# Will this change to a Trainium2 kernel pass its check?

The kernel runs 3 model parts in a row (sana, mpt1b, qwenmoe) on the 8 cores of one Trainium2 chip. It is written with Tile and Bass and kept as a source tree under src/, which a build step joins into one file. The check builds it, runs it in the instruction-level simulator with the race detector on, and compares the outputs with a reference. The source before the change passes.

## The change

~~~diff
--- a/src/mpt1b/out.py
+++ b/src/mpt1b/out.py
@@ -1,7 +1,7 @@
 from src.common import rank0
 from src.common.base import ALU, BF16, F32, P
 from src.common.stream import DESCRIPTOR
-from src.mpt1b.config import COLS, SLOTS
+from src.mpt1b.config import COLS
 from src.mpt1b.mlp import received
 def reduce(kn, s):
     acc, got = kn.psum("aux", [P, COLS], F32), received(kn, s)
@@ -11,9 +11,9 @@
     kn.nc.vector.tensor_tensor(out=y[:], in0=kn["m_x2", s][:], in1=acc[:], op=ALU.add)
 def rows(kn, s):
     return kn["g1"][:, s, 0:16, :].rearrange("p k t -> p (k t)")
-def send_rows(kn):
-    parts = [(lambda r, s=s: rows(kn, s)[:, COLS * r : COLS * (r + 1)], kn["y1", s][:]) for s in range(SLOTS)]
-    rank0.send(kn, parts, [rows(kn, s) for s in range(SLOTS)])
+def send_rows(kn, slots):
+    parts = [(lambda r, s=s: rows(kn, s)[:, COLS * r : COLS * (r + 1)], kn["y1", s][:]) for s in slots]
+    rank0.send(kn, parts, [rows(kn, s) for s in slots])
 def store(kn, s):
     kn.nc.sync.dma_start(out=kn.outs[1][s * P : (s + 1) * P, :], in_=rows(kn, s), max_dma_last_dim=DESCRIPTOR)
 
--- a/src/schedule.py
+++ b/src/schedule.py
@@ -81,6 +81,7 @@
     accs, ps = {0: mpt_qkv.begin(kn, 0)}, {}
     kn.stream.hold("m_begin", 0)
     kn.stream.load(mpt_loads.output(kn) + mpt_loads.up(kn))
+    kn.stream.later(mpt_loads.down(kn))
     qk = {0: mpt_qkv.finish(kn, 0, accs[0])}
     attend.slope_rows(kn)
     for s in range(3):
@@ -88,29 +89,32 @@
             accs[s + 1] = mpt_qkv.begin(kn, s + 1)
         mpt_qkv.turn_qk(kn, s, qk[s])
         ps[s] = [attend.scores(kn, s, h) for h in range(2)]
+        if s == 0:
+            oproj.project_out(kn, 3)
+            kn.stream.drip("o", 3, count=2)
+        if s == 1:
+            up.send_normal(kn, 3, up.second_norm(kn, 3))
         if s < 2:
             qk[s + 1] = mpt_qkv.finish(kn, s + 1, accs[s + 1])
             attend.send_mix(kn, s, ps[s])
-        if s == 0:
-            oproj.project_out(kn, 3)
-        if s == 1:
-            up.send_normal(kn, 3, up.second_norm(kn, 3))
+    hidden = up.up(kn, 3)
+    kn.stream.drip("up", 3)
+    attend.send_mix(kn, 2, ps[2])
     mpt_oproj.project(kn, 0)
-    attend.send_mix(kn, 2, ps[2])
-    hidden = up.up(kn, 3)
-    for s in range(1, 3):
-        mpt_oproj.project(kn, s)
+    up.send_hidden(kn, 3, hidden)
+    mpt_oproj.project(kn, 1)
+    kn.stream.drip("m_o", 1, count=2)
+    mpt_oproj.project(kn, 2)
     norms.send_normal(kn, "m_h2", 0, norms.second(kn, 0))
-    up.send_hidden(kn, 3, hidden)
+    down.down(kn, 3)
     for s in range(1, 3):
         norms.send_normal(kn, "m_h2", s, norms.second(kn, s))
+    kn.stream.drip("down", 3, count=3)
     hs = {0: mpt_mlp.up(kn, 0)}
     kn.stream.hold("m_up", 0, 0)
-    kn.stream.load(mpt_loads.down(kn))
     kn.stream.load(keys.load(kn, i) for i in range(4))
     kn.stream.load(q_loads.small(kn))
     kn.stream.load(q_loads.qkv(kn))
-    down.down(kn, 3)
     down.send_rows(kn)
     hs[1] = mpt_mlp.up(kn, 1)
     mpt_mlp.turn_hidden(kn, 0, hs[0])
@@ -136,18 +140,20 @@
     mpt_mlp.turn_hidden(kn, 2, hidden)
     q_qkv.rotate(kn)
     q_attend.new_score(kn)
-    mpt_mlp.down(kn, 2)
     q_qkv.masked(kn)
     out.reduce(kn, 1)
+    mpt_mlp.down(kn, 2)
+    out.send_rows(kn, (0, 1))
     scores = q_attend.scores(kn)
     q_attend.softmax(kn, scores)
+    q_attend.values(kn)
+    q_oproj.project(kn)
+    for s in range(2):
+        out.store(kn, s)
     out.reduce(kn, 2)
-    q_attend.values(kn)
-    out.send_rows(kn)
-    q_oproj.project(kn)
-    for s in range(3):
-        out.store(kn, s)
+    out.send_rows(kn, (2,))
     q_oproj.finish(kn)
+    out.store(kn, 2)
 def run(kn):
     with kn.tc.manual_schedule():
         head(kn)
~~~

## Review

The change reorders calls in src/schedule.py and splits send_rows in src/mpt1b/out.py. Which file defines later, drip, hold and load, and where is rank0.send defined?

~~~text
$ grep -rnE 'def (later|drip|hold|load|send|psum|take|__getitem__|__setitem__)\b' src
src/qwenmoe/keys.py:8:def load(kn, i):
src/sana/ln1.py:7:def load(kn, s):
src/common/rank0.py:8:def send(kn, parts, buffers):
src/common/arena.py:19:    def psum(self, tag, shape, dtype):
src/common/stream.py:13:    def load(self, pieces, queue=None):
src/common/stream.py:25:    def hold(self, *event):
src/common/stream.py:27:    def later(self, pieces):
src/common/stream.py:29:    def drip(self, *event, count=1):
src/common/stream.py:40:    def __getitem__(self, k):
src/common/order.py:3:def hold(kn, engine, event, reason):
src/common/columns.py:6:def send(kn, key, dst, cols, tail=0, spread=0):
src/common/exchange.py:17:    def send(self, key, dst, src, pattern, sizes=None, spread="repeat"):
src/common/kernel.py:16:    def __getitem__(self, name):
src/build.py:158:def load(name):
~~~

The search pointed to src/common/stream.py for load, hold, later and drip, and to src/common/rank0.py line 8 for send. How does src/common/arena.py place tiles, and what does it do when a new tile overlaps an older one?

~~~text
$ cat -n src/common/arena.py | sed -n '1,70p'
1	import concourse.bass as bass
2	from src.common.base import width
3	BANK = 2048
4	class Arena:
5	    def __init__(self, tc, stack, regions, places, banks):
6	        self.start, at = {}, 0
7	        for name, size in regions.items():
8	            self.start[name], at = (at, size), at + size
9	        self.places, self.banks = places, banks
10	        self.sbuf = stack.enter_context(tc.sbuf_pool(name="arena", bufs=1))
11	        self.bank = stack.enter_context(tc.tile_pool(name="banks", bufs=1, space=bass.MemoryType.PSUM))
12	    def tile(self, name, shape, dtype, part=None, at=0):
13	        region, offset, bufs = self.places[name]
14	        start, size = self.start[region]
15	        slot = -(-width(shape, dtype) // 32) * 32
16	        assert offset + at + bufs * slot <= size, f"{name}: {offset + at} + {bufs} x {slot} bytes in {region} of {size}"
17	        tag = name if part is None else f"{name}_{part}"
18	        return self.sbuf.tile(shape, dtype, name=tag, tag=tag, bufs=bufs, offset=start + offset + at)
19	    def psum(self, tag, shape, dtype):
20	        first, bufs = self.banks[tag]
21	        assert width(shape, dtype) <= BANK, f"{tag}: {shape} is more than a bank"
22	        return self.bank.tile(shape, dtype, name=tag, tag=tag, bufs=bufs, offset=first * BANK)
~~~

The arena gives each name a region, an offset and a slot count from places, and each PSUM tag a first bank from banks; overlap handling is left to the pool of the library. Which file holds the regions, places and banks tables?

~~~text
$ grep -rnE 'Arena\(|REGIONS|PLACES|BANKS|regions|places|banks' src
src/mpt1b/plan.py:2:PLACES = {
src/main.py:19:        kn = Kernel(tc, ins, outs, Arena(tc, stack, memory.REGIONS, memory.PLACES, memory.BANKS))
src/qwenmoe/plan.py:2:PLACES = {
src/sana/plan.py:3:PLACES = {
src/common/arena.py:5:    def __init__(self, tc, stack, regions, places, banks):
src/common/arena.py:7:        for name, size in regions.items():
src/common/arena.py:9:        self.places, self.banks = places, banks
src/common/arena.py:11:        self.bank = stack.enter_context(tc.tile_pool(name="banks", bufs=1, space=bass.MemoryType.PSUM))
src/common/arena.py:13:        region, offset, bufs = self.places[name]
src/common/arena.py:20:        first, bufs = self.banks[tag]
src/memory.py:1:from src.mpt1b.plan import PLACES as MPT1B
src/memory.py:2:from src.qwenmoe.plan import PLACES as QWENMOE
src/memory.py:3:from src.sana.plan import PLACES as SANA
src/memory.py:4:REGIONS = {
src/memory.py:27:PLACES = COMMON | SANA | MPT1B | QWENMOE
src/memory.py:28:BANKS = {"acc": (0, 4), "tp": (4, 2), "aux": (6, 2)}
~~~

The tables are in src/memory.py, with PLACES merged from COMMON, src/mpt1b/plan.py, src/sana/plan.py and src/qwenmoe/plan.py. Which region and offset does the mpt1b table give to the tiles of that layer?

~~~text
$ cat -n src/mpt1b/plan.py | sed -n '1,60p'
1	ROWS = 16 * 256 * 2
2	PLACES = {
3	    "mpt1b_q": ("r3", 0, 1), "mpt1b_k": ("r3", ROWS, 1), "mpt1b_v": ("r3", 2 * ROWS, 1), "mpt1b_o": ("r4", 0, 1),
4	    "mpt_up": ("r1", 0, 1), "mpt_down": ("r2", 0, 1),
5	    "m_qk": ("b", 0, 2), "m_v": ("b", 2048, 1), "m_kt": ("b", 3584, 1), "m_qt": ("b", 5120, 3), "m_p": ("b", 6656, 4), "m_pt": ("b", 9728, 2),
6	    "m_hid": ("b", 0, 2), "m_hid_t": ("b", 4096, 2), "m_part": ("r4", 0, 2),
7	    "m_x2": ("c", 0, 1), "y1": ("b", 9728, 3), "m_rows": ("kt", 4096, 2), "m_cols": ("kt", 5120, 5),
8	    "slope": ("con", 1952, 1), "slope_row": ("con", 1984, 1), "place": ("con", 2496, 1),
9	    "m_max": ("con", 3264, 4), "m_sum": ("con", 3392, 4), "m_rstd": ("con", 3520, 6), "gains": ("d", 1152, 1),
10	}
~~~

src/common/rank0.py line 8 holds the send that the change now uses twice for out. Which semaphores does src/common/exchange.py use for the sends?

~~~text
$ cat -n src/common/exchange.py | sed -n '1,80p'
1	from collections import deque
2	from src.common.base import GROUPS
3	DEPTH = 4
4	class Exchange:
5	    def __init__(self, kn, stack, sets, shared):
6	        self.cc = stack.enter_context(kn.tc.collective(replica_groups=GROUPS, sems=sets + DEPTH + 1, shared_outs=shared))
7	        self.free, self.ring = list(self.cc.sems[DEPTH + 1 :]), deque(self.cc.sems[:DEPTH])
8	        self.direct = self.cc.sems[DEPTH]
9	        self.sets, self.leaving = {}, deque()
10	        self.sent = kn.nc.gpsimd.remote_dma_broadcast_local_sem_inc
11	    def open(self, key):
12	        self.settle(DEPTH - 1)
13	        one = self.sets[key] = {"landed": self.free.pop(0), "left": self.ring[0], "due": 0, "sources": []}
14	        self.ring.rotate(-1)
15	        self.leaving.append(one)
16	        return one
17	    def send(self, key, dst, src, pattern, sizes=None, spread="repeat"):
18	        one = self.sets.get(key) or self.open(key)
19	        one["due"] += self.cc.remote_dma_broadcast_einops(
20	            dst, src, remote_sem=one["landed"], local_sem=one["left"], sizes=sizes, **{spread: pattern}
21	        )
22	        one["sources"].append(src)
23	    def arrived(self, key, buffers):
24	        self.cc.wait_inc(self.sets[key]["landed"], self.sets[key]["due"], acquire=buffers)
25	    def settle(self, leave=0):
26	        while len(self.leaving) > leave:
27	            one = self.leaving.popleft()
28	            n = self.sent * len(one["sources"])
29	            self.cc.wait_inc(one["left"], n, acquire_for_writing=one["sources"], block_collective=True)
~~~

One entry leaves ex.free per open. Where is the number sets given, and which calls pop or open?

~~~text
$ grep -rnE 'Exchange\(|Kernel\(|sets|SETS|ex\.(send|open|arrived|settle|free|direct)|rank0\.send|columns\.send|\bsend\(' src
src/mpt1b/mlp.py:22:        kn.ex.settle(2)
src/mpt1b/mlp.py:29:    kn.ex.send(("part", s), got, part[:].rearrange("p (r c) -> p r c", c=COLS), "R p S c -> S p R c", spread="rearrange")
src/mpt1b/mlp.py:30:    kn.ex.arrived(("part", s), [got])
src/mpt1b/attend.py:40:    send(kn, ("m_mix", s), kn["g0"][:, s], mix)
src/mpt1b/out.py:16:    rank0.send(kn, parts, [rows(kn, s) for s in range(SLOTS)])
src/mpt1b/norms.py:16:    send(kn, (key, s), kn["g1"][:, s], turn(kn, h, "m_cols", 2, "act", ways=2), spread=16)
src/main.py:10:SETS = 45
src/main.py:19:        kn = Kernel(tc, ins, outs, Arena(tc, stack, memory.REGIONS, memory.PLACES, memory.BANKS))
src/main.py:27:        kn.ex = Exchange(kn, stack, SETS, [kn[t][:] for t in ("g0", "g1", "stats", "q_ht", ("x", 0), ("x", 1), ("x", 2), ("x", 3))])
src/qwenmoe/norm.py:14:    send(kn, ("q_h", 0), kn["q_ht"], out, spread=16)
src/qwenmoe/oproj.py:15:    rank0.send(kn, [(lambda r: got[SEQS * r : SEQS * (r + 1), :], part)], [got])
src/sana/down.py:20:    rank0.send(kn, parts, [kn["x", s][:] for s in range(4)])
src/sana/mix.py:26:    send(kn, ("mix", s), kn["g0"][:, s], cols, spread=16)
src/sana/up.py:23:    send(kn, ("h2", s), kn["g1"][:, s], turn(kn, h, "cols", 3, "act", ways=2), tail=TAIL, spread=16)
src/sana/up.py:30:    send(kn, ("hid", s), kn["g0"][:, s], turn(kn, h[:, 0:COLS], "cols", 4, "dve", ways=4), spread=HID_P // 8)
src/schedule.py:119:    kn.ex.settle(1)
src/schedule.py:156:        kn.ex.settle()
src/common/norm.py:7:    kn.ex.send(key, dst, st[rows, :], "R p c -> S p R c")
src/common/norm.py:8:    kn.ex.arrived(key, [dst])
src/common/rank0.py:8:def send(kn, parts, buffers):
src/common/rank0.py:10:    landed = ex.free.pop(0)
src/common/rank0.py:16:                dst(rank), src, remote_sem=landed, local_sem=ex.direct,
src/common/rank0.py:20:        ex.cc.wait_inc(ex.direct, sent, acquire_for_writing=[src for _, src in parts], block_collective=True)
src/common/columns.py:6:def send(kn, key, dst, cols, tail=0, spread=0):
src/common/columns.py:11:        kn.ex.send(key, done[0], cols[:, 0:blocks, :], SPREAD, sizes={"q": spread})
src/common/columns.py:14:        kn.ex.send(key, done[0], cols[:, 0:blocks, :], MAIN)
src/common/columns.py:17:        kn.ex.send(key, done[1], cols[0:tail, blocks, :], TAIL, sizes={"a": 2})
src/common/columns.py:18:    kn.ex.arrived(key, done)
src/common/exchange.py:5:    def __init__(self, kn, stack, sets, shared):
src/common/exchange.py:6:        self.cc = stack.enter_context(kn.tc.collective(replica_groups=GROUPS, sems=sets + DEPTH + 1, shared_outs=shared))
src/common/exchange.py:9:        self.sets, self.leaving = {}, deque()
src/common/exchange.py:13:        one = self.sets[key] = {"landed": self.free.pop(0), "left": self.ring[0], "due": 0, "sources": []}
src/common/exchange.py:17:    def send(self, key, dst, src, pattern, sizes=None, spread="repeat"):
src/common/exchange.py:18:        one = self.sets.get(key) or self.open(key)
src/common/exchange.py:24:        self.cc.wait_inc(self.sets[key]["landed"], self.sets[key]["due"], acquire=buffers)
~~~

SETS is 45 at src/main.py line 10, and one entry leaves ex.free per open and per rank0.send. Line 10 of src/common/rank0.py pops ex.free once per send, so a second out send takes one semaphore more. Line 7 of src/common/norm.py opens further keys, and the sole rank0.send lines are three. Where are the calls that reach norm.py's send?

~~~text
$ grep -rnE 'send_stats|norm\.(send|start|share)|send_normal|send_hidden|send_mix|def .*key|for s in range|SLOTS =|LAYERS|ln_stats|\bcollect|gathered\(' src
src/mpt1b/config.py:6:SLOTS = 3
src/mpt1b/attend.py:34:def send_mix(kn, s, ps):
src/mpt1b/out.py:15:    parts = [(lambda r, s=s: rows(kn, s)[:, COLS * r : COLS * (r + 1)], kn["y1", s][:]) for s in range(SLOTS)]
src/mpt1b/out.py:16:    rank0.send(kn, parts, [rows(kn, s) for s in range(SLOTS)])
src/mpt1b/norms.py:9:def center(kn, key, s, x, gain):
src/mpt1b/norms.py:10:    mv, h = norm.gathered(kn, (key, s)), kn.tile("m_rows", [P, COLS], BF16)
src/mpt1b/norms.py:15:def send_normal(kn, key, s, h):
src/mpt1b/oproj.py:6:    for s in range(SLOTS):
src/mpt1b/oproj.py:14:    norm.send_stats(kn, ("m_x2", s), x2)
src/main.py:23:        for s in range(4):
src/qwenmoe/norm.py:6:def send_normal(kn):
src/qwenmoe/norm.py:8:    norm.send_stats(kn, ("q_x", 0), y[:], TOKENS)
src/qwenmoe/norm.py:16:    mv = norm.gathered(kn, ("q_x", 0), SEQS)
src/sana/down.py:13:        norm.send_stats(kn, ("x3", s), x3[:, 0:256])
src/sana/down.py:16:    for s in range(4):
src/sana/down.py:20:    rank0.send(kn, parts, [kn["x", s][:] for s in range(4)])
src/sana/mix.py:25:def send_mix(kn, s, cols):
src/sana/config.py:3:SLOTS = (128, 256, 384, 0)
src/sana/state.py:6:def collect(kn):
src/sana/state.py:10:        for s in range(4):
src/sana/state.py:13:        for s in range(4):
src/sana/up.py:16:    mv, r = norm.gathered(kn, ("x2", s)), kn.tile("rstd", [P, 1], F32)
src/sana/up.py:22:def send_normal(kn, s, h):
src/sana/up.py:29:def send_hidden(kn, s, h):
src/sana/qkv.py:18:def keys_values(kn, slots, turns, between=()):
src/sana/ln1.py:19:    st = kn.tile("ln_stats", [P, PARTS, 6], F32)
src/sana/oproj.py:14:    for s in range(4):
src/sana/oproj.py:21:    norm.send_stats(kn, ("x2", s), x2)
src/schedule.py:20:    xs = [ln1.normal(kn, s) for s in range(2)]
src/schedule.py:43:    state.collect(kn)
src/schedule.py:45:    for s in range(1, 4):
src/schedule.py:48:            mix.send_mix(kn, s - 2, mix.turn_mix(kn, mixes[s - 2]))
src/schedule.py:50:    mix.send_mix(kn, 2, mix.turn_mix(kn, mixes[2]))
src/schedule.py:55:    up.send_normal(kn, 0, up.second_norm(kn, 0))
src/schedule.py:58:    for s in range(1, 3):
src/schedule.py:59:        up.send_normal(kn, s, up.second_norm(kn, s))
src/schedule.py:62:    up.send_hidden(kn, 0, hs[0])
src/schedule.py:65:    up.send_hidden(kn, 1, hs[1])
src/schedule.py:66:    up.send_hidden(kn, 2, hs[2])
src/schedule.py:71:    norms.send_normal(kn, "h1", 0, norms.first(kn, 0))
(65 lines in all)
~~~

Counted terms: 22 columns sets, 11 stats, 3 part and now 4 row sends give 40, under 45. Open: m_qk and m_v in b, now that send_normal(3) precedes finish(2). How large are these mpt1b tiles, and which engine fills them?

~~~text
$ cat -n src/mpt1b/qkv.py | sed -n '1,50p'
1	from src.common import transpose
2	from src.common.base import ALU, BF16, F32, P
3	from src.common.matmul import accumulate
4	from src.mpt1b.config import COLS, HEADS, KT, SCALE, SLOTS
5	def prepare(kn):
6	    kn.keep("m_v", [P, SLOTS, COLS], BF16)
7	    kn.keep("m_kt", [P, HEADS, SLOTS * P], BF16)
8	def begin(kn, s):
9	    accs = [kn.psum("acc", [P, COLS], F32) for _ in range(3)]
10	    kn.kept["event", "m_begin", s] = multiply(kn, s, accs, range(KT // 2))
11	    return accs
12	def multiply(kn, s, accs, ks):
13	    weights = [[kn[f"mpt1b_{n}"][k] for k in ks] for n in "qkv"]
14	    outs = [(a[:], w) for a, w in zip(accs, weights)]
15	    return accumulate(kn, [kn["g1"][:, s, k, :] for k in ks], outs, first=ks[0] == 0, last=ks[-1] == KT - 1)
16	def finish(kn, s, accs):
17	    kn.kept["event", "m_qkv", s] = multiply(kn, s, accs, range(KT // 2, KT))
18	    r, qk = kn["m_rstd", ("x3", s)][:], kn.tile("m_qk", [P, 2 * COLS], BF16)
19	    kn.nc.vector.tensor_scalar(out=qk[:, 0:COLS], in0=accs[0][:], scalar1=r, scalar2=SCALE, op0=ALU.mult, op1=ALU.mult)
20	    kn.evac.scale(qk[:, COLS:], accs[1][:], r, "act")
21	    kn.evac.scale(kn["m_v"][:, s, :], accs[2][:], r, "act")
22	    return qk
23	def turn_qk(kn, s, qk):
24	    ps = transpose.blocks(kn, qk, 4)
25	    qt = kn.keep("m_qt", [P, HEADS, P], BF16, slot=s)
26	    kn.evac.copy(qt[:], ps[:, 0:2, :], "dve")
27	    kn.evac.copy(kn["m_kt"][:, :, s * P : (s + 1) * P], ps[:, 2:4, :], "dve")
~~~

In src/common/columns.py turn makes the cols tile and send hands it to the exchange. What shape has the tile, and which engines write it before the exchange reads it?

~~~text
$ cat -n src/common/columns.py | sed -n '1,45p'
1	from src.common import transpose
2	from src.common.base import BF16, P
3	MAIN = "R p c t -> S p (R c) t"
4	SPREAD = "R (q k) c t -> S (R q) (k c) t"
5	TAIL = "R (p a) t -> S (R p) a t"
6	def send(kn, key, dst, cols, tail=0, spread=0):
7	    blocks = cols.shape[1] - (1 if tail else 0)
8	    if spread:
9	        n = blocks * cols.shape[0]
10	        done = [dst[0 : 8 * spread, 0 : n // spread, :]]
11	        kn.ex.send(key, done[0], cols[:, 0:blocks, :], SPREAD, sizes={"q": spread})
12	    else:
13	        done = [dst[:, 0:16, :]]
14	        kn.ex.send(key, done[0], cols[:, 0:blocks, :], MAIN)
15	    if tail:
16	        done.append(dst[0 : 4 * tail, 16:18, :])
17	        kn.ex.send(key, done[1], cols[0:tail, blocks, :], TAIL, sizes={"a": 2})
18	    kn.ex.arrived(key, done)
19	def turn(kn, rows, name, n, engine=None, ways=1):
20	    ps = transpose.blocks(kn, rows, n, ways=ways)
21	    out = kn.tile(name, list(ps.shape), BF16)
22	    kn.evac.copy(out[:], ps[:], engine)
23	    return out
~~~

The scores and send_mix of src/mpt1b/attend.py stand on both sides of the moved calls. Which tiles in b do they hold across project_out(3) and send_normal(3)?

~~~text
$ cat -n src/mpt1b/attend.py | sed -n '1,60p'
1	from src.common import softmax, transpose
2	from src.common.base import BF16, F32, P
3	from src.common.columns import send
4	from src.mpt1b.config import HEADS, SLOTS
5	ROWS = 33
6	def slope_loads(kn):
7	    slope = kn.keep("slope", [ROWS, HEADS], BF16)
8	    kn.nc.gpsimd.memset(slope[:], 0.0)
9	    return [(slope, [(slope[p : p + 1, :], kn.ins["mpt1b_slope"][:].unsqueeze(0)) for p in (0, 32)])]
10	def prepare(kn):
11	    place = kn.keep("place", [ROWS, SLOTS, P], BF16)
12	    kn.nc.gpsimd.memset(place[:], 0.0)
13	    for p, pattern in ((0, [[0, SLOTS], [1, P]]), (32, [[P, SLOTS], [0, P]])):
14	        kn.nc.gpsimd.iota(place[p : p + 1, :, :], pattern=pattern, base=0, channel_multiplier=0, allow_small_or_imprecise_dtypes=True)
15	def slope_rows(kn):
16	    row = kn.keep("slope_row", [ROWS, HEADS, P], BF16)
17	    kn.nc.vector.tensor_copy(out=row[:], in_=kn["slope"][:].unsqueeze(2).to_broadcast([ROWS, HEADS, P]))
18	def scores(kn, s, h):
19	    nc, n = kn.nc, (s + 1) * P
20	    sc = kn.psum("aux", [P, n], F32)
21	    nc.tensor.matmul(sc[:], lhsT=kn["m_qt", s][:, h, :], rhs=kn["m_kt"][:, h, 0:n], start=True, stop=False)
22	    nc.tensor.matmul(sc[:], lhsT=kn["slope_row"][:, h, :], rhs=kn["place"][:].rearrange("p a b -> p (a b)")[:, 0:n], start=False, stop=False)
23	    nc.tensor.matmul(sc[:, n - P : n], lhsT=kn.const.ident[:], rhs=kn.const.causal[:], start=False, stop=True)
24	    p = kn.tile("m_p", [P, n], BF16)
25	    softmax.rows(kn, p[:], sc[:])
26	    return p
27	def values(kn, s, h, p, out):
28	    ps = transpose.blocks(kn, p, s + 1)
29	    pt = kn.tile("m_pt", [P, s + 1, P], BF16)
30	    kn.evac.copy(pt[:], ps[:], ("act", "dve")[h])
31	    for r in range(s + 1):
32	        v = kn["m_v"][:, r, h * P : (h + 1) * P]
33	        kn.nc.tensor.matmul(out, lhsT=v, rhs=pt[:, r, :], start=r == 0, stop=r == s)
34	def send_mix(kn, s, ps):
35	    acc = kn.psum("acc", [P, HEADS, P], F32)
36	    for h, p in enumerate(ps):
37	        values(kn, s, h, p, acc[:, h, :])
38	    mix = kn.tile("m_cols", [P, HEADS, P], BF16)
39	    kn.evac.copy(mix[:], acc[:], "act")
40	    send(kn, ("m_mix", s), kn["g0"][:, s], mix)
~~~

m_qk has 1024 bytes a slot; finish(2) writes qk of slot 2 after send_normal(3) in the change. Which lines allocate cols, so that the slot of h2 3 can be counted?

~~~text
$ grep -rnE '"cols"|turn_mix|def (turn_queries|tile|keep|evac)|"(m_)?cols"|def project|psum\("(acc|aux)"' src
src/mpt1b/mlp.py:7:    halves = [kn.psum("acc", [P, HALF], F32) for _ in range(2)]
src/mpt1b/mlp.py:25:        acc = kn.psum("acc", [P, HALF], F32)
src/mpt1b/plan.py:7:    "m_x2": ("c", 0, 1), "y1": ("b", 9728, 3), "m_rows": ("kt", 4096, 2), "m_cols": ("kt", 5120, 5),
src/mpt1b/attend.py:20:    sc = kn.psum("aux", [P, n], F32)
src/mpt1b/attend.py:35:    acc = kn.psum("acc", [P, HEADS, P], F32)
src/mpt1b/attend.py:38:    mix = kn.tile("m_cols", [P, HEADS, P], BF16)
src/mpt1b/qkv.py:9:    accs = [kn.psum("acc", [P, COLS], F32) for _ in range(3)]
src/mpt1b/out.py:7:    acc, got = kn.psum("aux", [P, COLS], F32), received(kn, s)
src/mpt1b/norms.py:16:    send(kn, (key, s), kn["g1"][:, s], turn(kn, h, "m_cols", 2, "act", ways=2), spread=16)
src/mpt1b/oproj.py:8:def project(kn, s):
src/mpt1b/oproj.py:9:    acc = kn.psum("acc", [P, COLS], F32)
src/main.py:17:def tile_stack_sana_mpt1b_qwenmoe_kernel(tc, ins, outs):
src/qwenmoe/attend.py:10:    sc, qm = kn.psum("aux", [SEQS, HEADS, PAST], F32), scratch.view(kn, "masked")
src/qwenmoe/attend.py:40:    acc, cache = kn.psum("aux", [P, HEADS, SEQS], F32), kn["values"]
src/qwenmoe/qkv.py:5:def project(kn):
src/qwenmoe/qkv.py:6:    accs = [kn.psum("acc", [SEQS, COLS], F32) for _ in range(3)]
src/qwenmoe/oproj.py:8:def project(kn):
src/qwenmoe/oproj.py:11:        acc = kn.psum("acc", [SEQS, CHUNK], F32)
src/qwenmoe/oproj.py:21:        acc, at = kn.psum("acc", [SEQS, CHUNK], F32), slice(c, c + CHUNK)
src/sana/mix.py:8:    ps = kn.psum("aux", [P, HW + 16], F32)
src/sana/mix.py:23:def turn_mix(kn, rows, name="cols"):
src/sana/project.py:4:def project(kn, name, buf, w, s, rows):
src/sana/project.py:5:    acc = kn.psum("acc", [P, COLS], F32)
src/sana/state.py:8:    ps = kn.psum("aux", [P, 3, 132], F32)
src/sana/plan.py:6:    "sana_k": ("b", 0, 1), "sana_v": ("b", 2304, 1), "cols": ("b", 0, 5),
src/sana/up.py:23:    send(kn, ("h2", s), kn["g1"][:, s], turn(kn, h, "cols", 3, "act", ways=2), tail=TAIL, spread=16)
src/sana/up.py:30:    send(kn, ("hid", s), kn["g0"][:, s], turn(kn, h[:, 0:COLS], "cols", 4, "dve", ways=4), spread=HID_P // 8)
src/sana/qkv.py:19:    accs = [[kn.psum("acc", [P, HW], F32) for _ in range(2)] for _ in slots]
src/sana/qkv.py:33:    pq, ks = kn.psum("acc", [P, HW], F32), range(KT)
src/sana/qkv.py:38:def turn_queries(kn, q):
src/sana/oproj.py:17:def project_out(kn, s):
src/schedule.py:48:            mix.send_mix(kn, s - 2, mix.turn_mix(kn, mixes[s - 2]))
src/schedule.py:50:    mix.send_mix(kn, 2, mix.turn_mix(kn, mixes[2]))
src/schedule.py:53:    last = mix.turn_mix(kn, mixes[3], "mix3")
src/common/arena.py:12:    def tile(self, name, shape, dtype, part=None, at=0):
src/common/kernel.py:11:    def keep(self, name, shape, dtype, slot=None):
~~~

Cols has five slots in b, and they follow from 0. Terms before h2 3: three mix, three h2, three hid, nine in all. Hid width 4 blocks of P BF16 is 1024, so slot 4 likely is b 4096 to 5120, inside m_kt (3584 on). The engine behind act was not shown. Which lines of src/common set it, and the shape that blocks returns?

~~~text
$ grep -rnE 'ways|nc\.scalar|"act"|"dve"|arena\.tile|def (copy|scale|blocks|tile|keep)|psum|scalar\.|^P =|P =|128' src/common
src/common/transpose.py:2:def blocks(kn, src, n, rows=P, ways=1):
src/common/transpose.py:3:    width = P if ways == 1 else src.shape[1] // ways if n == ways else P
src/common/transpose.py:4:    ps = kn.psum("tp", [width, n, rows], BF16)
src/common/transpose.py:6:        if c < ways and ways > 1:
src/common/transpose.py:7:            col = src[:, 0 : ways * width].rearrange("t (i c) -> t c i", c=ways)[:, c, :]
src/common/rank0.py:5:ARMS = 128
src/common/base.py:2:P = 128
src/common/arena.py:12:    def tile(self, name, shape, dtype, part=None, at=0):
src/common/arena.py:19:    def psum(self, tag, shape, dtype):
src/common/stream.py:38:            self.tiles.append(kn.arena.tile(name, [P, b - a, columns], BF16, part=i, at=a * columns * 2))
src/common/evac.py:5:        self.nc, self.busy = nc, {"act": 0.0, "dve": 0.0}
src/common/evac.py:7:        cost = {"act": ACT_NS[0] + n * ACT_NS[1], "dve": DVE_NS[0] + n * DVE_NS[1]}
src/common/evac.py:11:    def copy(self, out, in_, engine=None):
src/common/evac.py:12:        if self.pick(out.free_size(), engine) == "act":
src/common/evac.py:13:            return self.nc.scalar.copy(out=out, in_=in_)
src/common/evac.py:16:        if self.pick(out.free_size(), engine) == "act":
src/common/evac.py:17:            return self.nc.scalar.activation(out=out, in_=in_, func=ACTF.Relu)
src/common/evac.py:19:    def scale(self, out, in_, by, engine=None):
src/common/evac.py:20:        if self.pick(out.free_size(), engine) == "act":
src/common/evac.py:21:            return self.nc.scalar.activation(out=out, in_=in_, func=ACTF.Copy if isinstance(by, float) else ACTF.Identity, scale=by)
src/common/evac.py:24:        if self.pick(out.free_size(), engine) == "act":
src/common/evac.py:25:            return self.nc.scalar.activation(out=out, in_=in_, func=ACTF.Identity, scale=by, bias=plus)
src/common/vectors.py:14:    ps, out = kn.psum("tp", [P, n], BF16), kn.keep(name, [P, n], F32)
src/common/columns.py:19:def turn(kn, rows, name, n, engine=None, ways=1):
src/common/columns.py:20:    ps = transpose.blocks(kn, rows, n, ways=ways)
src/common/softmax.py:7:    nc.scalar.activation(out=out, in_=scores, func=ACTF.Exp, bias=top[:], accum_out=total[:])
src/common/kernel.py:5:        self.tile, self.psum = arena.tile, arena.psum
src/common/kernel.py:11:    def keep(self, name, shape, dtype, slot=None):
~~~

The last lines show that copy and scale for act run on nc.scalar. In the changed order that engine meets the cols copy of h2 3 before finish(2). The open parts are the size of a cols slot, likely 1024 bytes, and which slot h2 3 takes.

## Verdict

1. The change moves send_normal(3) ahead of finish(2) and send_mix(1), drips mpt_down early and splits the y1 send.
2. Nine cols tiles precede h2 3: three mix, three h2, three hid. With five slots from b 0, which of them h2 3 takes is open. Four blocks of 128 BF16 make a 1024-byte slot, so slot 4 is 4096 to 5120. m_kt is 3584 to 5120 (src/mpt1b/plan.py line 5; qkv.py line 7).
3. m_kt is written from turn_qk(0) and last read by scores(2, 1) (attend.py line 21).
4. Before, finish(2) stood ahead of the copy.
5. Now nc.scalar holds the copy (columns.py line 22, act) ahead of qkv.py lines 20 and 21. scores(2) needs turn_qk(2), which needs qk from line 20, queued behind that copy.
6. Row sends: 22 + 11 + 3 + 4 = 40 sets, under 45.
7. Late out.reduce(2) and y1 against qwenmoe tiles: not read, open. The cycle weighs most.

Forecast: deadlock.

## The check

~~~text
tile_stack_sana_mpt1b_qwenmoe.py: 49 modules, 1260 lines
E   concourse.bass_interp.DeadlockException: Deadlock detected!
E   Tile scaled_1554 (needed by I-1555, InstTensorScalarPtr from src/sana/up.py:19) is waiting for a slot of tag 'scaled' (without tag= or offset=, a tile's tag is its name) of pool 'arena' (bufs=1); live tiles on the bytes of that tag's free slots: m_p_1529, m_p_1541.
E   If tiles on the same bytes must be live at the same time, give one of them other bytes, for example with offset= or a larger ring window.
Core 0 deadlocked waiting for tile slot scaled_1554 (space=SB, bytes=143360, tag=Some("scaled_arena_95")) in I-1555
(cores stuck: [0]; every core's waits and its program are in check.log)
1 failed
~~~

## Finding the cause

The build did find a cycle, but on scaled_1554 against m_p_1529 and m_p_1541, not on cols and m_kt. scaled lies at b 7520 and m_p at b 6656 with four slots. How do lines 86 to 116 of the changed src/schedule.py now order second_norm(3), scores and send_mix?

~~~text
$ cat -n src/schedule.py | sed -n '77,156p'
77	def mpt1b(kn):
78	    turn_keys = iter(zip(range(keys.CHUNKS), ("act", "dve") * 4))
79	    mpt_qkv.prepare(kn)
80	    mpt_oproj.prepare(kn)
81	    accs, ps = {0: mpt_qkv.begin(kn, 0)}, {}
82	    kn.stream.hold("m_begin", 0)
83	    kn.stream.load(mpt_loads.output(kn) + mpt_loads.up(kn))
84	    kn.stream.later(mpt_loads.down(kn))
85	    qk = {0: mpt_qkv.finish(kn, 0, accs[0])}
86	    attend.slope_rows(kn)
87	    for s in range(3):
88	        if s < 2:
89	            accs[s + 1] = mpt_qkv.begin(kn, s + 1)
90	        mpt_qkv.turn_qk(kn, s, qk[s])
91	        ps[s] = [attend.scores(kn, s, h) for h in range(2)]
92	        if s == 0:
93	            oproj.project_out(kn, 3)
94	            kn.stream.drip("o", 3, count=2)
95	        if s == 1:
96	            up.send_normal(kn, 3, up.second_norm(kn, 3))
97	        if s < 2:
98	            qk[s + 1] = mpt_qkv.finish(kn, s + 1, accs[s + 1])
99	            attend.send_mix(kn, s, ps[s])
100	    hidden = up.up(kn, 3)
101	    kn.stream.drip("up", 3)
102	    attend.send_mix(kn, 2, ps[2])
103	    mpt_oproj.project(kn, 0)
104	    up.send_hidden(kn, 3, hidden)
105	    mpt_oproj.project(kn, 1)
106	    kn.stream.drip("m_o", 1, count=2)
107	    mpt_oproj.project(kn, 2)
108	    norms.send_normal(kn, "m_h2", 0, norms.second(kn, 0))
109	    down.down(kn, 3)
110	    for s in range(1, 3):
111	        norms.send_normal(kn, "m_h2", s, norms.second(kn, s))
112	    kn.stream.drip("down", 3, count=3)
113	    hs = {0: mpt_mlp.up(kn, 0)}
114	    kn.stream.hold("m_up", 0, 0)
115	    kn.stream.load(keys.load(kn, i) for i in range(4))
116	    kn.stream.load(q_loads.small(kn))
117	    kn.stream.load(q_loads.qkv(kn))
118	    down.send_rows(kn)
119	    hs[1] = mpt_mlp.up(kn, 1)
120	    mpt_mlp.turn_hidden(kn, 0, hs[0])
121	    mpt_mlp.down(kn, 0)
122	    mpt_mlp.turn_hidden(kn, 1, hs[1])
123	    kn.ex.settle(1)
124	    for _ in range(4):
125	        keys.turn(kn, *next(turn_keys))
126	    kn.stream.load(keys.load(kn, i) for i in range(4, 8))
127	    mpt_mlp.down(kn, 1)
128	    for s in range(4):
129	        down.store(kn, s)
130	    kn.stream.load(q_loads.values(kn))
131	    out.reduce(kn, 0)
132	    q_norm.send_normal(kn)
133	    hidden = mpt_mlp.up(kn, 2)
134	    for _ in range(4):
135	        keys.turn(kn, *next(turn_keys))
136	    return hidden
137	def last(kn, hidden):
138	    kn.stream.load(q_loads.output(kn))
139	    q_qkv.project(kn)
140	    mpt_mlp.turn_hidden(kn, 2, hidden)
141	    q_qkv.rotate(kn)
142	    q_attend.new_score(kn)
143	    q_qkv.masked(kn)
144	    out.reduce(kn, 1)
145	    mpt_mlp.down(kn, 2)
146	    out.send_rows(kn, (0, 1))
147	    scores = q_attend.scores(kn)
148	    q_attend.softmax(kn, scores)
149	    q_attend.values(kn)
150	    q_oproj.project(kn)
151	    for s in range(2):
152	        out.store(kn, s)
153	    out.reduce(kn, 2)
154	    out.send_rows(kn, (2,))
155	    q_oproj.finish(kn)
156	    out.store(kn, 2)
~~~

The late out.reduce(2) was left open against the tiles of the third layer. Which tiles does src/qwenmoe/plan.py place in b, c and r4, where y1, m_x2 and m_part lie?

~~~text
$ cat -n src/qwenmoe/plan.py | sed -n '1,30p'
1	ROWS = 16 * 256 * 2
2	PLACES = {
3	    "qwenmoe_q": ("r3", 0, 1), "qwenmoe_k": ("r3", ROWS, 1), "qwenmoe_v": ("r3", 2 * ROWS, 1), "q_wo": ("r1", 0, 1),
4	    "key_t": ("kt", 0, 1), "k_raw": ("a", 0, 4), "values": ("x", 0, 1), "q_ht": ("st", 2112, 1),
5	    "q_rows": ("c", 6720, 1), "q_cols": ("c", 7744, 1), "q_bias": ("b", 8192, 1), "q_cos": ("d", 0, 1), "q_sin": ("d", 256, 1), "q_p": ("con", 1984, 1), "sum_tmp": ("con", 768, 1), "eye16": ("con", 768, 1),
6	}
~~~

The late out.reduce(2) reads what received returns. Where does src/mpt1b/mlp.py put the received parts?

~~~text
$ cat -n src/mpt1b/mlp.py | sed -n '1,40p'
1	from src.common import transpose
2	from src.common.base import ACTF, BF16, F32, P
3	from src.common.matmul import accumulate
4	from src.mpt1b.config import COLS, D, KT, UP
5	HALF = 512
6	def up(kn, s):
7	    halves = [kn.psum("acc", [P, HALF], F32) for _ in range(2)]
8	    w, h, r = kn["mpt_up"], kn.tile("m_hid", [P, UP], BF16), kn["m_rstd", ("m_x2", s)][:]
9	    lhs = [kn["g1"][:, s, k, :] for k in range(KT)]
10	    for i, a in enumerate(halves):
11	        kn.kept["event", "m_up", s, i] = accumulate(kn, lhs, [(a[:], [w[k][:, i * HALF : (i + 1) * HALF] for k in range(KT)])])
12	        kn.nc.scalar.activation(out=h[:, i * HALF : (i + 1) * HALF], in_=a[:], func=ACTF.Gelu_apprx_tanh, scale=r)
13	    return h
14	def turn_hidden(kn, s, h):
15	    ps = transpose.blocks(kn, h, UP // P)
16	    ht = kn.keep("m_hid_t", [P, UP // P, P], BF16, slot=s)
17	    for i, e in enumerate(("dve", "act")):
18	        kn.evac.copy(ht[:, 4 * i : 4 * i + 4, :], ps[:, 4 * i : 4 * i + 4, :], e)
19	def down(kn, s):
20	    w, ht = kn["mpt_down"], kn["m_hid_t", s]
21	    if s == 2:
22	        kn.ex.settle(2)
23	    part = kn.tile("m_part", [P, D], BF16)
24	    for c in range(0, D, HALF):
25	        acc = kn.psum("acc", [P, HALF], F32)
26	        accumulate(kn, [ht[:, k, :] for k in range(UP // P)], [(acc[:], [w[k][:, c : c + HALF] for k in range(UP // P)])])
27	        kn.evac.copy(part[:, c : c + HALF], acc[:], ("dve", "act")[c // HALF % 2])
28	    got = received(kn, s)
29	    kn.ex.send(("part", s), got, part[:].rearrange("p (r c) -> p r c", c=COLS), "R p S c -> S p R c", spread="rearrange")
30	    kn.ex.arrived(("part", s), [got])
31	def received(kn, s):
32	    return kn["g0"][:, s, 0:16, :].rearrange("p (r c) t -> p r (c t)", c=2)
~~~

The whole output of the failed run is in check.log. Which waits does check.log list for the stuck engines?

~~~text
$ grep -rnE 'm_p_1529|m_p_1541|scaled_1554|cols_|waiting|Deadlock|blocked' check.log
3:Core 0, ins I-1556, InstTensorScalarPtr from src/sana/up.py:20 deadlocked waiting for instruction I-1555, InstTensorScalarPtr from src/sana/up.py:19 to complete in instruction I-1556
4:Core 0, ins I-1558, InstMatmult from src/common/transpose.py:10 deadlocked waiting for instruction I-1556, InstTensorScalarPtr from src/sana/up.py:20 to complete in instruction I-1558
5:Core 0, ins I-1559, InstMatmult from src/common/transpose.py:10 deadlocked waiting for instruction I-1556, InstTensorScalarPtr from src/sana/up.py:20 to complete in instruction I-1559
6:Core 0, ins I-1559, InstMatmult from src/common/transpose.py:10 deadlocked waiting for instruction I-1558, InstMatmult from src/common/transpose.py:10 to start in instruction I-1559
7:Core 0, ins I-1560, InstMatmult from src/common/transpose.py:10 deadlocked waiting for instruction I-1556, InstTensorScalarPtr from src/sana/up.py:20 to complete in instruction I-1560
8:Core 0, ins I-1560, InstMatmult from src/common/transpose.py:10 deadlocked waiting for instruction I-1559, InstMatmult from src/common/transpose.py:10 to start in instruction I-1560
9:Core 0, ins I-1560, InstMatmult from src/common/transpose.py:10 deadlocked waiting for instruction I-1558, InstMatmult from src/common/transpose.py:10 to start in instruction I-1560
10:Core 0, ins I-1562, InstTensorCopy from src/common/evac.py:13 deadlocked waiting for instruction I-1559, InstMatmult from src/common/transpose.py:10 to complete in instruction I-1562
11:Core 0, ins I-1562, InstTensorCopy from src/common/evac.py:13 deadlocked waiting for instruction I-1558, InstMatmult from src/common/transpose.py:10 to complete in instruction I-1562
12:Core 0, ins I-1562, InstTensorCopy from src/common/evac.py:13 deadlocked waiting for instruction I-1560, InstMatmult from src/common/transpose.py:10 to complete in instruction I-1562
13:Core 0, ins I-1564, InstRemoteDMABroadcastHostgenTriggerAnt from src/common/exchange.py:19 deadlocked waiting for instruction I-1562, InstTensorCopy from src/common/evac.py:13 to complete in instruction I-1564
14:Core 0, ins I-1565, InstRemoteDMABroadcastHostgenTriggerAnt from src/common/exchange.py:19 deadlocked waiting for instruction I-1562, InstTensorCopy from src/common/evac.py:13 to complete in instruction I-1565
15:Core 0, ins I-1565, InstRemoteDMABroadcastHostgenTriggerAnt from src/common/exchange.py:19 deadlocked waiting for instruction I-1564, InstRemoteDMABroadcastHostgenTriggerAnt from src/common/exchange.py:19 to start in instruction I-1565
16:Core 0, ins I-1566, InstRemoteWaitInc from src/common/exchange.py:24 deadlocked waiting for instruction I-1564, InstRemoteDMABroadcastHostgenTriggerAnt from src/common/exchange.py:19 to complete in instruction I-1566
17:Core 0, ins I-1566, InstRemoteWaitInc from src/common/exchange.py:24 deadlocked waiting for instruction I-1565, InstRemoteDMABroadcastHostgenTriggerAnt from src/common/exchange.py:19 to complete in instruction I-1566
[cut]
~~~

The printed lines 3 to 17 of check.log show a chain: up.py line 20 waits for line 19, the transposes for line 20, then the copy of evac.py line 13, the sends and the wait of exchange.py line 24. received(2) lies in g0 slot 2, and line 153 reads it after q_oproj.project. Where does src/qwenmoe/oproj.py put its own got, on bytes of g0 or elsewhere?

~~~text
$ cat -n src/qwenmoe/oproj.py | sed -n '1,30p'
1	from src.common import rank0
2	from src.common.base import BF16, F32, P
3	from src.common.matmul import accumulate
4	from src.mpt1b.out import rows
5	from src.qwenmoe import scratch
6	from src.qwenmoe.config import D, HEADS, SEQS
7	CHUNK = 512
8	def project(kn):
9	    part, w, mix = scratch.view(kn, "part"), kn["q_wo"], scratch.view(kn, "mix")
10	    for c in range(0, D, CHUNK):
11	        acc = kn.psum("acc", [SEQS, CHUNK], F32)
12	        accumulate(kn, [mix[:, h, :] for h in range(HEADS)], [(acc[:], [w[h][:, c : c + CHUNK] for h in range(HEADS)])])
13	        kn.evac.copy(part[:, c : c + CHUNK], acc[:], ("dve", "act")[c // CHUNK % 2])
14	    got = received(kn)
15	    rank0.send(kn, [(lambda r: got[SEQS * r : SEQS * (r + 1), :], part)], [got])
16	def received(kn):
17	    return kn["g0"][:, 0, 0:16, :].rearrange("p k t -> p (k t)")
18	def finish(kn):
19	    got, x, y = received(kn), rows(kn, 0), scratch.view(kn, "rows")
20	    for c in range(0, D, CHUNK):
21	        acc, at = kn.psum("acc", [SEQS, CHUNK], F32), slice(c, c + CHUNK)
22	        accumulate(kn, [kn.const.odd16[:], kn.const.sum16[:]], [(acc[:], [x[:, at], got[:, at]])])
23	        kn.evac.copy(y[:, at], acc[:], ("dve", "act")[c // CHUNK % 2])
24	    kn.nc.sync.dma_start(out=kn.outs[2][:, :], in_=y)
~~~

Views of shared buffers may also be made elsewhere. Which lines of src/qwenmoe use g0, g1 or scratch views?

~~~text
$ grep -rnE 'g0|g1|def view|scratch|q_bias|y1' src/qwenmoe
src/qwenmoe/norm.py:7:    y = kn["y1", 0]
src/qwenmoe/scratch.py:4:    "q": ("g1", 0, (16, 2, 128), BF16), "v": ("g1", 512, (16, 256), BF16), "masked": ("g1", 1024, (128, 2, 16, 16), BF16),
src/qwenmoe/scratch.py:5:    "pt": ("g1", 2048, (128, 4, 16), BF16), "mix": ("g1", 2176, (128, 2, 16), BF16), "diag": ("g1", 2240, (16, 2, 16), BF16),
src/qwenmoe/scratch.py:6:    "small": ("g1", 2304, (16, 6, 2), F32), "cross": ("g1", 2560, (16, 4, 128), F32),
src/qwenmoe/scratch.py:7:    "qk": ("g0", 0, (16, 4, 128), F32), "turned": ("g0", 2048, (16, 4, 128), F32),
src/qwenmoe/scratch.py:8:    "part": ("g0", 0, (16, 2048), BF16), "rows": ("g1", 0, (16, 2048), BF16),
src/qwenmoe/scratch.py:10:def view(kn, name):
src/qwenmoe/plan.py:5:    "q_rows": ("c", 6720, 1), "q_cols": ("c", 7744, 1), "q_bias": ("b", 8192, 1), "q_cos": ("d", 0, 1), "q_sin": ("d", 256, 1), "q_p": ("con", 1984, 1), "sum_tmp": ("con", 768, 1), "eye16": ("con", 768, 1),
src/qwenmoe/loads.py:18:    bias, cos, sin = kn.keep("q_bias", [16, 3, COLS], BF16), kn.keep("q_cos", [16, 2, E // 2], BF16), kn.keep("q_sin", [16, 2, E // 2], BF16)
src/qwenmoe/attend.py:2:from src.qwenmoe import keys, scratch
src/qwenmoe/attend.py:5:    dve, small = kn.nc.vector, scratch.view(kn, "small")
src/qwenmoe/attend.py:6:    product = scratch.view(kn, "cross")[:, 0:HEADS, :]
src/qwenmoe/attend.py:7:    dve.tensor_tensor(out=product, in0=scratch.view(kn, "turned")[:, HEADS:, :], in1=scratch.view(kn, "q"), op=ALU.mult)
src/qwenmoe/attend.py:10:    sc, qm = kn.psum("aux", [SEQS, HEADS, PAST], F32), scratch.view(kn, "masked")
src/qwenmoe/attend.py:16:    dve, act, small = kn.nc.vector, kn.nc.scalar, scratch.view(kn, "small")
src/qwenmoe/attend.py:29:    diag = scratch.view(kn, "diag")
src/qwenmoe/attend.py:38:    pt = scratch.view(kn, "pt")
src/qwenmoe/attend.py:42:        pe.matmul(acc[:, h, :], lhsT=scratch.view(kn, "v")[:, h * E : (h + 1) * E], rhs=scratch.view(kn, "diag")[:, h, :], start=True, stop=False)
src/qwenmoe/attend.py:47:    kn.evac.copy(scratch.view(kn, "mix"), acc[:], "dve")
src/qwenmoe/qkv.py:3:from src.qwenmoe import norm, scratch
src/qwenmoe/qkv.py:9:    r, qk = norm.scale(kn), scratch.view(kn, "qk").rearrange("p a b -> p (a b)")
src/qwenmoe/qkv.py:10:    for i, out in enumerate((qk[:, 0:COLS], qk[:, COLS:], scratch.view(kn, "v"))):
src/qwenmoe/qkv.py:11:        kn.nc.vector.scalar_tensor_tensor(out=out, in0=accs[i][:], scalar=r, in1=kn["q_bias"][:, i, :], op0=ALU.mult, op1=ALU.add)
src/qwenmoe/qkv.py:15:    qk, out, cross = (scratch.view(kn, n) for n in ("qk", "turned", "cross"))
src/qwenmoe/qkv.py:22:    dve.tensor_scalar(out=scratch.view(kn, "q"), in0=out[:, 0:HEADS, :], scalar1=SCALE, scalar2=None, op0=ALU.mult)
src/qwenmoe/qkv.py:26:        kn.nc.tensor.transpose(out=ps[:, h, :], in_=scratch.view(kn, "q")[:, h, :], identity=kn.const.ident[0:SEQS, 0:SEQS])
src/qwenmoe/qkv.py:29:        kn.nc.vector.tensor_tensor(out=scratch.view(kn, "masked")[:, h], in0=q, in1=kn.const.eye16[:], op=ALU.mult)
src/qwenmoe/oproj.py:5:from src.qwenmoe import scratch
src/qwenmoe/oproj.py:9:    part, w, mix = scratch.view(kn, "part"), kn["q_wo"], scratch.view(kn, "mix")
src/qwenmoe/oproj.py:17:    return kn["g0"][:, 0, 0:16, :].rearrange("p k t -> p (k t)")
src/qwenmoe/oproj.py:19:    got, x, y = received(kn), rows(kn, 0), scratch.view(kn, "rows")
~~~

got of src/qwenmoe/oproj.py is g0 slot 0, which reduce(0) read earlier, while received(2) is g0 slot 2. scratch.py lines 4 to 8 put views into g0 and g1; the y1 rows of slots 0 and 1 now land earlier in g1. At which slot does view start?

~~~text
$ grep -rnE . src/qwenmoe/scratch.py
1:from src.common.base import BF16, F32
2:SIZE = {F32: 4, BF16: 2}
3:VIEWS = {
4:    "q": ("g1", 0, (16, 2, 128), BF16), "v": ("g1", 512, (16, 256), BF16), "masked": ("g1", 1024, (128, 2, 16, 16), BF16),
5:    "pt": ("g1", 2048, (128, 4, 16), BF16), "mix": ("g1", 2176, (128, 2, 16), BF16), "diag": ("g1", 2240, (16, 2, 16), BF16),
6:    "small": ("g1", 2304, (16, 6, 2), F32), "cross": ("g1", 2560, (16, 4, 128), F32),
7:    "qk": ("g0", 0, (16, 4, 128), F32), "turned": ("g0", 2048, (16, 4, 128), F32),
8:    "part": ("g0", 0, (16, 2048), BF16), "rows": ("g1", 0, (16, 2048), BF16),
9:}
10:def view(kn, name):
11:    buf, at, shape, dtype = VIEWS[name]
12:    flat = kn[buf][0 : shape[0], 3, :, :].rearrange("p k t -> p (k t)")
13:    if dtype == F32:
14:        flat = flat.bitcast(F32)
15:    n = 1
16:    for d in shape[1:]:
17:        n *= d
18:    at //= SIZE[dtype]
19:    flat = flat[:, at : at + n]
20:    if len(shape) == 3:
21:        return flat.rearrange("p (a b) -> p a b", a=shape[1])
22:    return flat.rearrange("p (a b c) -> p a b c", a=shape[1], b=shape[2]) if len(shape) == 4 else flat
~~~

The scratch views start at slot 3 of g0 and g1, so the early y1 rows in g1 slots 0 and 1 do not touch them, and got in g0 slot 0 does not touch received(2). The cycle in check.log remains the cause. Does placing the normal of slot 3 behind send_mix(1) let the build finish, with the rest of the change kept?

scaled lies at b 7520 and has 280*4 = 1120 bytes, so it ends at 8640 (src/sana/plan.py line 7, up.py line 18). m_p lies at b 6656 in four slots up to m_pt at 9728. At s == 1 the change calls second_norm(3) at line 96 of src/schedule.py, after scores(1) made two m_p tiles at line 91 and before send_mix(1) reads them at line 99. On nc.vector, up.py line 19 waits for m_p_1529 and m_p_1541. check.log then shows line 20 and the transposes waiting behind it, and send_mix(1), which would free m_p, stands after those on the tensor engine. Before the change both calls preceded second_norm(3).

~~~diff
--- a/src/schedule.py
+++ b/src/schedule.py
@@ -92,11 +92,11 @@
         if s == 0:
             oproj.project_out(kn, 3)
             kn.stream.drip("o", 3, count=2)
-        if s == 1:
-            up.send_normal(kn, 3, up.second_norm(kn, 3))
         if s < 2:
             qk[s + 1] = mpt_qkv.finish(kn, s + 1, accs[s + 1])
             attend.send_mix(kn, s, ps[s])
+        if s == 1:
+            up.send_normal(kn, 3, up.second_norm(kn, 3))
     hidden = up.up(kn, 3)
     kn.stream.drip("up", 3)
     attend.send_mix(kn, 2, ps[2])
~~~

The build likely gets past scaled, because send_mix(1) then frees its two m_p tiles ahead of second_norm(3). The kernel likely passes. The risk that remains is the early up(3), ahead of send_mix(2), and the late out.reduce(2).

~~~text
tile_stack_sana_mpt1b_qwenmoe.py: 49 modules, 1260 lines
Relative error of output 0 in the simulator: 2.700e-03
Relative error of output 1 in the simulator: 4.009e-03
Relative error of output 2 in the simulator: 4.916e-03
1 passed
~~~

The fix was run again with one part left out at a time (lines of the changed kernel):
- src/schedule.py:95: needed; without it: E   concourse.bass_interp.DeadlockException: Deadlock detected!
- src/schedule.py:100: needed; without it: E   concourse.bass_interp.WorkerFailure: Worker process crashed during simulation: 1 (exit code 1), 2 (exit code 1), 3 (exit code 1), 4 (exit code 1), 5 (exit code 1), 6 (exit code 1), 7 (exit code 1)

## Why

The change put second_norm(3) and send_normal(3) after scores(1) but before finish(2) and send_mix(1). In region b, scaled (7520 to 8640) lies within the span of the m_p slots (6656 to 9728). The build stopped because scaled_1554, needed at src/sana/up.py:19, waited for m_p_1529 and m_p_1541. check.log shows up.py:20 and transposes waiting behind it, while send_mix(1), which reads the m_p tiles of scores(1), was written later. Moving the normal of slot 3 behind finish(2) and send_mix(1) passed; with the early call left in, the build deadlocked. The runs do not separate the two calls passed over, nor show the forecast's cycle of cols and m_kt. In these runs, second_norm(3) between scores(1) and send_mix(1) deadlocked the build; with send_mix(1) ahead of it, the source before the change and the fixed version passed.

Read before the verdict: src/common/arena.py:1-70, src/mpt1b/plan.py:1-60, src/common/exchange.py:1-80, src/mpt1b/qkv.py:1-50, src/common/columns.py:1-45, src/mpt1b/attend.py:1-60.
